# Will this change to a Trainium2 kernel pass its check?

The kernel runs 3 model parts in a row (gemma1b, dsv2, olmo1) on the 8 cores of one Trainium2 chip. It is written with Tile and Bass and kept as a source tree under src/, which a build step joins into one file. The check builds it, runs it in the instruction-level simulator with the race detector on, and compares the outputs with a reference. The source before the change passes.

## The change

~~~diff
--- a/src/common/setup.py
+++ b/src/common/setup.py
@@ -7,7 +7,8 @@
 AT = WEIGHT + 138496
 TEMPS = {
     "grow": (AT, [128, 128], BF16),
-    "grow0": (AT + 11520, [128, 128], BF16),
+    "norm": (AT + 11520, [128, 9], BF16),
+    "norm32": (AT + 11552, [128, 9], F32),
     "key1": (AT + 256, [128, 8, 48], I32),
     "late": (AT + 8448, [128, 2, 384], F32),
     "own": (AT + 3328, [128, 2, 128], BF16),
@@ -25,7 +26,7 @@
     return t
 def load_first(nc, ins, c, t):
     nc.scalar.preload_act_table_set(LOG_EXP)
-    nc.scalar.dma_start(t.grow0[:9, :], ins["gemma1b_g_a"].rearrange("(r d) -> r d", d=128))
+    nc.scalar.dma_start(t.norm[:], ins["gemma1b_g_a"].rearrange("(p k) -> p k", k=9))
     for name, (first, rows, _, _) in GAINS.items():
         if 0 < first < LATER:
             nc.scalar.dma_start(t.grow[first - 9 : first - 9 + rows, :], ins[name].rearrange("(r d) -> r d", d=128))
@@ -53,12 +54,6 @@
     for at, count, added, factor in [*GAINS.values(), (92, 2, 0.0, 1.0)]:
         if first <= at < last:
             dve.up(nc.vector.tensor_scalar(c.gain[:, at : at + count], got[:, at - first : at - first + count], added, factor, ALU.add, ALU.mult))
-def fill_norm(nc, lanes, arena, c, t):
-    bank = arena.banks[1]
-    with lanes.section("setup.norm", [c.ident, c.gain, t.grow0, bank]) as s:
-        rows = s.pe.up(nc.tensor.transpose(half(bank)[:, 0:9], t.grow0[:9, :], c.ident[:9, :9]))
-        nc.vector.wait_ge(s.pe.sem, rows)
-        gains(nc, s.dve, c, half(bank), 0, 9)
 def fill_first(nc, lanes, arena, c, t):
     b = arena.banks
     uses = [c.ident, c.gain, c.cos1, c.sin1, c.cosq, c.sinq, t.grow, t.own, t.query, b[0], b[2]]
--- a/src/gemma1b/entry.py
+++ b/src/gemma1b/entry.py
@@ -1,35 +1,36 @@
 from concourse import bass
 from src.common import norms
 from src.common.arena import half
-from src.common.consts import ALU, EPS, gain
+from src.common.consts import ALU, D1, EPS
 from src.gemma1b.config import OWN, TILES, TURN
 def load(nc, ins, m, pid):
     nc.sync.dma_start(m.xo[:OWN, :], ins["gemma1b_x"].rearrange("(j c) d -> c j d", c=8)[bass.ds(pid, 1), :, :].rearrange("o j d -> (o j) d"))
 def root(env, m):
     nc, lanes, c, b = env.nc, env.lanes, env.c, env.banks
-    with lanes.section("gemma.root", [m.xo, m.xt, m.sq, m.rs, c.ident, c.ident32, c.ones, c.eps, b[6], b[7]]) as s:
+    with lanes.section("gemma.root", [m.xo, m.sq, m.rs, c.ident, c.ident32, c.ones, c.eps, b[6], b[7]]) as s:
         pe, act, dve = s.pe, s.act, s.dve
         nc.vector.memset(c.ones[:], 1.0)
         for i, value in enumerate(EPS):
             nc.vector.memset(c.eps[:, i : i + 1], value)
         ident = dve.up(nc.vector.tensor_copy(c.ident[:], c.ident32[:]))
         nc.tensor.wait_ge(dve.sem, ident)
+        spread = m.xo[:OWN, :].rearrange("t (p k) -> t k p", k=TILES)
         for k in range(TILES):
-            last = nc.tensor.transpose(half(b[6])[:, 48 * k : 48 * k + 48], m.xo[:OWN, 128 * k : 128 * k + 128], c.ident[:OWN, :OWN])
+            last = nc.tensor.transpose(half(b[6])[:, 48 * k : 48 * k + 48], spread[:, k, :], c.ident[:OWN, :OWN])
         own = pe.up(last)
-        flat = lambda t: t[:].rearrange("p n t -> p (n t)")
         nc.scalar.wait_ge(pe.sem, own)
-        sq = act.up(norms.squares(nc, flat(m.sq), half(b[6])[:, 0:432]))
-        nc.vector.wait_ge(act.sem, sq)
-        dve.up(nc.vector.tensor_copy(flat(m.xt), half(b[6])[:, 0:432]))
+        sq = act.up(norms.squares(nc, m.sq[:].rearrange("p n t -> p (n t)"), half(b[6])[:, 0:432]))
         nc.tensor.wait_ge(act.sem, sq)
         total = pe.up(norms.total(nc, c.ones, b[7][:, :OWN], lambda k: m.sq[:, k, :], TILES))
         norms.root(nc, s, m.rs[:], b[7][:, :OWN], c.eps[:, 0:1], (pe, total))
-def run(env, m):
-    nc, lanes, c = env.nc, env.lanes, env.c
-    with lanes.section("gemma.entry", [m.xt, m.xg, m.rs, m.hmine, c.gain]) as s:
+def run(env, m, t):
+    nc, lanes, c, b = env.nc, env.lanes, env.c, env.banks
+    with lanes.section("gemma.entry", [m.xg, m.rs, m.hmine, t.norm, t.norm32, b[6]]) as s:
         dve = s.dve
-        xg = dve.up(nc.vector.tensor_tensor(m.xg[:], m.xt[:], norms.over_tokens(gain(c, "gemma1b_g_a"), OWN), ALU.mult))
+        got = dve.up(nc.vector.tensor_scalar(t.norm32[:], t.norm[:], 1.0, D1, ALU.add, ALU.mult))
+        nc.vector.wait_ge(dve.sem, got)
+        x = half(b[6])[:, 0:432].rearrange("p (n t) -> p n t", n=TILES)
+        xg = dve.up(nc.vector.tensor_tensor(m.xg[:], x, norms.over_tokens(t.norm32[:], OWN), ALU.mult))
         nc.vector.wait_ge(dve.sem, xg)
         halves = lambda ap: ap.rearrange("p n (s t) -> p s n t", s=2)
         for i in range(2):
@@ -40,4 +41,12 @@
         copies = pair(m.hmine[:, 0:2, :, :]).unsqueeze(1).to_broadcast([128, 2, 432])
         dve.up(nc.vector.tensor_copy(m.hmine[:, 2:6, :, :].rearrange("p (r s) n t -> p r (s n t)", r=2), copies))
         s.act.up(nc.scalar.copy(pair(m.hmine[:, 6:8, :, :]), pair(m.hmine[:, 0:2, :, :])))
+def residual(env, m):
+    nc, c, b = env.nc, env.c, env.banks
+    with env.lanes.section("gemma.residual", [m.xo, m.xt, c.ident, b[7]]) as s:
+        for k in range(TILES):
+            last = nc.tensor.transpose(half(b[7])[:, 48 * k : 48 * k + 48], m.xo[:OWN, 128 * k : 128 * k + 128], c.ident[:OWN, :OWN])
+        own = s.pe.up(last)
+        nc.vector.wait_ge(s.pe.sem, own)
+        s.dve.up(nc.vector.tensor_copy(m.xt[:].rearrange("p n t -> p (n t)"), half(b[7])[:, 0:432]))
 
--- a/src/gemma1b/layer.py
+++ b/src/gemma1b/layer.py
@@ -3,7 +3,8 @@
 def rows(env, name):
     return env.ins["gemma1b_" + name].rearrange("(k p) n -> p k n", p=128)
 def attention_loads(env, m):
-    return [[(w, rows(env, name))] for w, name in ((m.wk, "w_k"), (m.wv, "w_v"), (m.wq, "w_q"), (m.wo, "w_o"))]
+    runs = lambda name: env.ins["gemma1b_" + name].rearrange("(p k) n -> p k n", k=9)
+    return [[(m.wk, runs("w_k"))], [(m.wv, runs("w_v"))], [(m.wq, runs("w_q"))], [(m.wo, rows(env, "w_o"))]]
 def lift_loads(env, m):
     return [(m.gate, rows(env, "w_gate")), *pieces(m.up, rows(env, "w_up"), (3,))]
 def lower_loads(env, m):
--- a/src/schedule.py
+++ b/src/schedule.py
@@ -58,13 +58,13 @@
     stream.run(first)
     with Round(tc, [g.hq[:], g.kvall[:], g.ysums0[:], g.ysums1[:], g.hall0[:], g.hall1[:]]) as r:
         g_entry.root(env, g)
-        setup.fill_norm(nc, env.lanes, env.arena, env.c, t)
-        g_entry.run(env, g)
+        g_entry.run(env, g, t)
         r.scatter(0, g.hmine[:])
         setup.fill_first(nc, env.lanes, env.arena, env.c, t)
         g_keys.run(env, g)
         r.gather(1, g.kvo[:])
         setup.mask(nc, env.lanes, env.c, t)
+        g_entry.residual(env, g)
         g_queries.run(env, g)
         stream.gate()
         stream.batch(*wo)
~~~

## Review

The change lays the gemma1b_g_a gains out per partition, drops fill_norm, keeps x in bank 6 and moves the residual copy later. Where do the temporaries of src/common/setup.py lie, and do the new norm and norm32 tiles overlap a live one?

~~~text
$ cat -n src/common/setup.py | sed -n '1,80p'
1	import numpy as np
2	from concourse import bass, mybir
3	from src.common.arena import BF16, F32, WEIGHT, half
4	from src.common.consts import ALU, FAR, GAINS, LATER, LOG_EXP, ROWS
5	from src.common import tables
6	I32 = mybir.dt.int32
7	AT = WEIGHT + 138496
8	TEMPS = {
9	    "grow": (AT, [128, 128], BF16),
10	    "grow0": (AT + 11520, [128, 128], BF16),
11	    "key1": (AT + 256, [128, 8, 48], I32),
12	    "late": (AT + 8448, [128, 2, 384], F32),
13	    "own": (AT + 3328, [128, 2, 128], BF16),
14	    "query": (AT + 7424, [128, 2, 2, 128], BF16),
15	    "turns": (AT + 3840, [128, 256], F32),
16	    "grow2": (AT + 4864, [128, 128], BF16),
17	    "key2": (AT + 5120, [128, 8, 32], I32),
18	    "cs2": (AT + 6144, [128, 2, 2, 32], BF16),
19	    "cs2r": (AT + 6400, [128, 2, 2, 4, 32], BF16),
20	}
21	def place(nc, arena):
22	    t = arena.lay("setup", TEMPS)
23	    t.tables = nc.inline_tensor(np.concatenate([tables.identity(), tables.quarter_turn(32), tables.quarter_turn(64)], axis=1), "tables32")
24	    t.where = nc.inline_tensor(tables.positions(), "positions32")
25	    return t
26	def load_first(nc, ins, c, t):
27	    nc.scalar.preload_act_table_set(LOG_EXP)
28	    nc.scalar.dma_start(t.grow0[:9, :], ins["gemma1b_g_a"].rearrange("(r d) -> r d", d=128))
29	    for name, (first, rows, _, _) in GAINS.items():
30	        if 0 < first < LATER:
31	            nc.scalar.dma_start(t.grow[first - 9 : first - 9 + rows, :], ins[name].rearrange("(r d) -> r d", d=128))
32	def load_own(nc, ins, c, t, pid):
33	    for i, name in enumerate(("cos", "sin")):
34	        mine = ins["gemma1b_" + name].rearrange("(j c) d -> c j d", c=8)[bass.ds(pid, 1), :, :]
35	        nc.sync.dma_start(t.own[:48, i, :], mine.rearrange("o j d -> (o j) d"))
36	        tiles = ins["gemma1b_" + name].rearrange("(s k p) d -> s p k d", s=2, p=96)
37	        nc.sync.dma_start(t.query[:96, i, :, :], tiles[bass.ds(pid % 2, 1), :, :, :].rearrange("o p k d -> (o p) k d"))
38	    nc.sync.dma_start(c.pos[:, 2:6], t.where[:, bass.ds(pid * 4 + 2, 4)])
39	    nc.gpsimd.iota(t.key1[:], [[1, 8], [8, 48]], base=0, channel_multiplier=0)
40	def load_rest(nc, ins, c, t):
41	    nc.sync.dma_start(t.turns[:], t.tables[:, 128:384])
42	    nc.sync.dma_start(c.pos[:, 0:2], t.where[:, 0:2])
43	    for name, (first, rows, _, _) in GAINS.items():
44	        if first >= LATER:
45	            at = first - LATER
46	            nc.sync.dma_start(t.grow2[at : at + rows, :], ins[name].rearrange("(r d) -> r d", d=128))
47	    for row, name in ((92 - LATER, "olmo1_cos"), (93 - LATER, "olmo1_sin")):
48	        twice = ins[name][:, :].unsqueeze(1).to_broadcast([1, 2, 64])
49	        nc.sync.dma_start(t.grow2[row : row + 1, :].rearrange("p (r d) -> p r d", r=2), twice)
50	    for i, name in enumerate(("cos", "sin")):
51	        nc.sync.dma_start(t.cs2[:, i, :, :], ins["dsv2_" + name].rearrange("(q p) d -> p q d", p=128))
52	def gains(nc, dve, c, got, first, last):
53	    for at, count, added, factor in [*GAINS.values(), (92, 2, 0.0, 1.0)]:
54	        if first <= at < last:
55	            dve.up(nc.vector.tensor_scalar(c.gain[:, at : at + count], got[:, at - first : at - first + count], added, factor, ALU.add, ALU.mult))
56	def fill_norm(nc, lanes, arena, c, t):
57	    bank = arena.banks[1]
58	    with lanes.section("setup.norm", [c.ident, c.gain, t.grow0, bank]) as s:
59	        rows = s.pe.up(nc.tensor.transpose(half(bank)[:, 0:9], t.grow0[:9, :], c.ident[:9, :9]))
60	        nc.vector.wait_ge(s.pe.sem, rows)
61	        gains(nc, s.dve, c, half(bank), 0, 9)
62	def fill_first(nc, lanes, arena, c, t):
63	    b = arena.banks
64	    uses = [c.ident, c.gain, c.cos1, c.sin1, c.cosq, c.sinq, t.grow, t.own, t.query, b[0], b[2]]
65	    with lanes.section("setup", uses) as s:
66	        pe, act, dve = s.pe, s.act, s.dve
67	        count = LATER - 9
68	        rows = pe.up(nc.tensor.transpose(half(b[0])[:, 0:count], t.grow[:count, :], c.ident[:count, :count]))
69	        for i in range(2):
70	            last = nc.tensor.transpose(half(b[2])[:, 64 * i : 64 * i + 48], t.own[:48, i, :], c.ident[:48, :48])
71	            for k in range(2):
72	                at = 128 + 192 * i + 96 * k
73	                last = nc.tensor.transpose(half(b[2])[:, at : at + 96], t.query[:96, i, k, :], c.ident[:96, :96])
74	        own = pe.up(last)
75	        nc.scalar.wait_ge(pe.sem, own)
76	        nc.scalar.copy(c.cos1[:], half(b[2])[:, 0:48])
77	        nc.scalar.copy(c.sin1[:], half(b[2])[:, 64:112])
78	        nc.scalar.copy(c.cosq[:], half(b[2])[:, 128:320])
79	        act.up(nc.scalar.copy(c.sinq[:], half(b[2])[:, 320:512]))
80	        nc.vector.wait_ge(pe.sem, rows)
~~~

TEMPS puts late at AT+8448 through AT+11520 (2*384*4 bytes), so norm at AT+11520 (18 bytes) and norm32 at AT+11552 (36 bytes) stay within the 256 bytes of grow0. What order does the round in src/schedule.py give, and what follows gemma.root?

~~~text
$ cat -n src/schedule.py | sed -n '1,80p'
1	import src.dsv2.attn_out as d_attn_out
2	import src.dsv2.entry as d_entry
3	import src.dsv2.ffn as d_ffn
4	import src.dsv2.fold as d_fold
5	import src.dsv2.keys as d_keys
6	import src.dsv2.latent as d_latent
7	import src.dsv2.layer as d_layer
8	import src.dsv2.mix as d_mix
9	import src.dsv2.output as d_output
10	import src.dsv2.plan as d_plan
11	import src.dsv2.queries as d_queries
12	import src.dsv2.scores as d_scores
13	import src.gemma1b.attn_out as g_attn_out
14	import src.gemma1b.entry as g_entry
15	import src.gemma1b.ffn as g_ffn
16	import src.gemma1b.fold as g_fold
17	import src.gemma1b.keys as g_keys
18	import src.gemma1b.layer as g_layer
19	import src.gemma1b.mix as g_mix
20	import src.gemma1b.output as g_output
21	import src.gemma1b.plan as g_plan
22	import src.gemma1b.queries as g_queries
23	import src.gemma1b.scores as g_scores
24	import src.olmo1.cache as o_cache
25	import src.olmo1.entry as o_entry
26	import src.olmo1.layer as o_layer
27	import src.olmo1.mix as o_mix
28	import src.olmo1.output as o_output
29	import src.olmo1.plan as o_plan
30	import src.olmo1.scores as o_scores
31	import src.olmo1.token as o_token
32	from src.common import setup
33	from src.common.consts import GELU, LOG_EXP, SILU
34	from src.common.env import Env
35	from src.common.exchange import Round, on_rank0
36	def run(tc, ins, outs, stack):
37	    nc = tc.nc
38	    env = Env(tc, ins, stack)
39	    g = env.arena.lay("gemma", g_plan.TABLE)
40	    d = env.arena.lay("dsv2", d_plan.TABLE)
41	    o = env.arena.lay("olmo", o_plan.TABLE)
42	    t = setup.place(nc, env.arena)
43	    with tc.manual_schedule():
44	        gemma_attention(env, g, d, t)
45	        gemma_ffn(env, g, d)
46	        dsv2_attention(env, d, g, o)
47	        dsv2_out(env, d, g, o)
48	        dsv2_ffn(env, d, o)
49	        tail(env, g, d, o, outs)
50	def gemma_attention(env, g, d, t):
51	    nc, tc, stream = env.nc, env.tc, env.stream
52	    nc.sync.dma_start(env.c.ident32[:], t.tables[:, 0:128])
53	    setup.load_first(nc, env.ins, env.c, t)
54	    pid = nc.sync.partition_id()
55	    g_entry.load(nc, env.ins, g, pid)
56	    setup.load_own(nc, env.ins, env.c, t, pid)
57	    *first, wo = g_layer.attention_loads(env, g)
58	    stream.run(first)
59	    with Round(tc, [g.hq[:], g.kvall[:], g.ysums0[:], g.ysums1[:], g.hall0[:], g.hall1[:]]) as r:
60	        g_entry.root(env, g)
61	        setup.fill_norm(nc, env.lanes, env.arena, env.c, t)
62	        g_entry.run(env, g)
63	        r.scatter(0, g.hmine[:])
64	        setup.fill_first(nc, env.lanes, env.arena, env.c, t)
65	        g_keys.run(env, g)
66	        r.gather(1, g.kvo[:])
67	        setup.mask(nc, env.lanes, env.c, t)
68	        g_queries.run(env, g)
69	        stream.gate()
70	        stream.batch(*wo)
71	        lifts = g_layer.lift_loads(env, g)
72	        stream.run([load] for load in lifts[:2])
73	        setup.load_rest(nc, env.ins, env.c, t)
74	        g_scores.run(env, g)
75	        g_mix.run(env, g)
76	        r.scatter(2, g.yhead0[:])
77	        r.scatter(3, g.yhead1[:])
78	        g_attn_out.run(env, g)
79	        stream.gate()
80	        stream.batch(lifts[2])
~~~

Those lines show root (60), run (62), fill_first (64), g_keys (65), mask (67), g_queries (68) and g_scores (74) in that order; residual would stand between mask and g_queries. Which lines of src/ touch xt, xg, xo, sq, hmine or grow0 in any model?

~~~text
$ grep -rnE '\bm\.(xt|xg|xo|sq|hmine)\b|\bg\.(xt|xg|xo|sq|hmine)\b|grow0|fill_norm|gemma1b_g_a' src
src/olmo1/entry.py:6:    uses = [x, m.mean, m.cen, m.cg, m.sq, m.rs, m.h, c.ones, c.gain, c.eps, b[6], b[7]]
src/olmo1/entry.py:16:        sq = act.up(norms.squares(nc, m.sq[:], m.cen[:]))
src/olmo1/entry.py:20:        total = pe.up(norms.total(nc, c.ones, b[7][:, :OWN], lambda k: m.sq[:, k, :], TILES))
src/gemma1b/attn_out.py:6:    uses = [m.ysums0, m.ysums1, c.ident, m.sq, m.xg, m.rs, m.t, m.xt, m.x1, m.h20, m.h21, c.ones, c.gain, c.eps, b[6], b[7], b[5]]
src/gemma1b/attn_out.py:20:        sq = act.up(norms.squares(nc, halves(m.sq[:]), y))
src/gemma1b/attn_out.py:22:        total = pe.up(norms.total(nc, c.ones, b[7][:, :OWN], lambda k: m.sq[:, k, :], TILES))
src/gemma1b/attn_out.py:24:        gains = gain(c, "gemma1b_g_a2").unsqueeze(2).unsqueeze(3).to_broadcast([128, TILES, 2, TURN])
src/gemma1b/attn_out.py:25:        yg = dve.up(nc.vector.tensor_tensor(halves(m.xg[:]), y, gains, ALU.mult))
src/gemma1b/attn_out.py:29:        t = dve.up(nc.vector.tensor_tensor(m.t[:], m.xg[:], norms.over_tiles(m.rs[:], TILES), ALU.mult))
src/gemma1b/attn_out.py:31:        x1 = dve.up(nc.vector.tensor_tensor(m.x1[:], m.xt[:], m.t[:], ALU.add))
src/gemma1b/attn_out.py:33:        sq = act.up(norms.squares(nc, m.sq[:], m.x1[:]))
src/gemma1b/attn_out.py:35:        xg = dve.up(nc.vector.tensor_tensor(m.xg[:], m.x1[:], norms.over_tokens(gain(c, "gemma1b_g_m"), OWN), ALU.mult))
src/gemma1b/attn_out.py:37:        total = pe.up(norms.total(nc, c.ones, b[5][:, :OWN], lambda k: m.sq[:, k, :], TILES))
src/gemma1b/attn_out.py:44:            s.free(dve, dve.up(nc.vector.tensor_tensor(out[:], m.xg[:, a:z, :], norms.over_tiles(m.rs[:], z - a), ALU.mult)), out)
src/gemma1b/entry.py:7:    nc.sync.dma_start(m.xo[:OWN, :], ins["gemma1b_x"].rearrange("(j c) d -> c j d", c=8)[bass.ds(pid, 1), :, :].rearrange("o j d -> (o j) d"))
src/gemma1b/entry.py:10:    with lanes.section("gemma.root", [m.xo, m.xt, m.sq, m.rs, c.ident, c.ident32, c.ones, c.eps, b[6], b[7]]) as s:
src/gemma1b/entry.py:18:            last = nc.tensor.transpose(half(b[6])[:, 48 * k : 48 * k + 48], m.xo[:OWN, 128 * k : 128 * k + 128], c.ident[:OWN, :OWN])
src/gemma1b/entry.py:22:        sq = act.up(norms.squares(nc, flat(m.sq), half(b[6])[:, 0:432]))
src/gemma1b/entry.py:24:        dve.up(nc.vector.tensor_copy(flat(m.xt), half(b[6])[:, 0:432]))
src/gemma1b/entry.py:26:        total = pe.up(norms.total(nc, c.ones, b[7][:, :OWN], lambda k: m.sq[:, k, :], TILES))
src/gemma1b/entry.py:30:    with lanes.section("gemma.entry", [m.xt, m.xg, m.rs, m.hmine, c.gain]) as s:
src/gemma1b/entry.py:32:        xg = dve.up(nc.vector.tensor_tensor(m.xg[:], m.xt[:], norms.over_tokens(gain(c, "gemma1b_g_a"), OWN), ALU.mult))
src/gemma1b/entry.py:36:            got = dve.up(nc.vector.tensor_tensor(m.hmine[:, i, :, :], halves(m.xg[:])[:, i, :, :], norms.over_tiles(m.rs[:, TURN * i : TURN * i + TURN], TILES), ALU.mult))
src/gemma1b/entry.py:40:        copies = pair(m.hmine[:, 0:2, :, :]).unsqueeze(1).to_broadcast([128, 2, 432])
src/gemma1b/entry.py:41:        dve.up(nc.vector.tensor_copy(m.hmine[:, 2:6, :, :].rearrange("p (r s) n t -> p r (s n t)", r=2), copies))
src/gemma1b/entry.py:42:        s.act.up(nc.scalar.copy(pair(m.hmine[:, 6:8, :, :]), pair(m.hmine[:, 0:2, :, :])))
src/gemma1b/keys.py:6:    uses = [m.hmine, m.wk, m.wv, m.kprod, m.kraw, m.ksq, m.krs, m.kvo, c.ones, c.gain, c.eps, c.cos1, c.sin1, *b[:4]]
src/gemma1b/keys.py:12:                last = nc.tensor.matmul(b[part][:, :OWN], m.wk[:, k, 128 * part : 128 * part + 128], m.hmine[:, 0:2, k, :], start=k == 0, stop=k == TILES - 1)
src/gemma1b/keys.py:16:                last = nc.tensor.matmul(b[2][:, OWN * part : OWN * part + OWN], m.wv[:, k, 128 * part : 128 * part + 128], m.hmine[:, 0:2, k, :], start=k == 0, stop=k == TILES - 1)
src/schedule.py:61:        setup.fill_norm(nc, env.lanes, env.arena, env.c, t)
src/schedule.py:63:        r.scatter(0, g.hmine[:])
src/common/setup.py:10:    "grow0": (AT + 11520, [128, 128], BF16),
src/common/setup.py:28:    nc.scalar.dma_start(t.grow0[:9, :], ins["gemma1b_g_a"].rearrange("(r d) -> r d", d=128))
src/common/setup.py:56:def fill_norm(nc, lanes, arena, c, t):
src/common/setup.py:58:    with lanes.section("setup.norm", [c.ident, c.gain, t.grow0, bank]) as s:
src/common/setup.py:59:        rows = s.pe.up(nc.tensor.transpose(half(bank)[:, 0:9], t.grow0[:9, :], c.ident[:9, :9]))
src/common/consts.py:8:    "gemma1b_g_a": (0, 9, 1.0, D1), "gemma1b_g_a2": (9, 9, 1.0, D1), "gemma1b_g_m": (18, 9, 1.0, D1), "gemma1b_g_m2": (27, 9, 1.0, D1),
src/dsv2/attn_out.py:6:    uses = [m.sums0, m.sums1, m.x1, m.sq, m.xg, m.rs, m.h0, m.h1, c.y0t, c.ident, c.ones, c.gain, c.eps, b[6], b[7]]
src/dsv2/attn_out.py:19:        sq = act.up(norms.squares(nc, m.sq[:], m.x1[:]))
src/dsv2/attn_out.py:21:        xg = dve.up(nc.vector.tensor_tensor(m.xg[:], m.x1[:], norms.over_tokens(gain(c, "dsv2_g_m"), OWN), ALU.mult))
(48 lines in all)
~~~

xt is read in src/gemma1b/attn_out.py line 31 and wk, wv meet hmine in src/gemma1b/keys.py lines 12 and 16. Which lines define lanes, sections and arena placement?

~~~text
$ grep -rnE '^class |^def |^    def ' src/common
src/common/arena.py:5:class Arena:
src/common/arena.py:6:    def __init__(self, nc, stack):
src/common/arena.py:12:    def lay(self, prefix, table):
src/common/arena.py:21:def half(bank):
src/common/stream.py:1:class Stream:
src/common/stream.py:3:    def __init__(self, tc):
src/common/stream.py:7:    def tick(self):
src/common/stream.py:10:    def gate(self, ahead=False):
src/common/stream.py:12:    def batch(self, *loads):
src/common/stream.py:22:    def run(self, batches):
src/common/stream.py:25:def pieces(tensor, source, cuts, dst=None):
src/common/tables.py:2:def identity():
src/common/tables.py:4:def quarter_turn(half):
src/common/tables.py:12:def positions():
src/common/order.py:2:class Line:
src/common/order.py:3:    def __init__(self, sem):
src/common/order.py:5:    def up(self, ins):
src/common/order.py:9:class Section:
src/common/order.py:10:    def __init__(self, tc, name, sems, uses):
src/common/order.py:14:    def __enter__(self):
src/common/order.py:19:    def free(self, line, count, *tensors):
src/common/order.py:22:    def __exit__(self, *exc):
src/common/order.py:29:class Lanes:
src/common/order.py:31:    def __init__(self, tc):
src/common/order.py:34:    def section(self, name, uses):
src/common/setup.py:21:def place(nc, arena):
src/common/setup.py:26:def load_first(nc, ins, c, t):
src/common/setup.py:32:def load_own(nc, ins, c, t, pid):
src/common/setup.py:40:def load_rest(nc, ins, c, t):
src/common/setup.py:52:def gains(nc, dve, c, got, first, last):
src/common/setup.py:56:def fill_norm(nc, lanes, arena, c, t):
src/common/setup.py:62:def fill_first(nc, lanes, arena, c, t):
src/common/setup.py:82:def mask(nc, lanes, c, t):
src/common/setup.py:92:def fill_rest(nc, lanes, arena, c, t):
src/common/consts.py:36:def gain(c, name):
src/common/leave.py:2:def rows(nc, s, banks, ident, src, tokens, tiles, out, first=()):
src/common/env.py:5:class Env:
src/common/env.py:6:    def __init__(self, tc, ins, stack):
src/common/ffn.py:2:def lift(nc, s, banks, tiles, depth, gate, up, moving, act_fn, act, hidden, columns, split=0, tick=None):
src/common/ffn.py:5:    def products(bank, at, w, m, ks):
(65 lines in all)
~~~

What does src/gemma1b/entry.py order in root and run before the change, which semaphores do those use and which banks do they write?

~~~text
$ cat -n src/gemma1b/entry.py | sed -n '1,44p'
1	from concourse import bass
2	from src.common import norms
3	from src.common.arena import half
4	from src.common.consts import ALU, EPS, gain
5	from src.gemma1b.config import OWN, TILES, TURN
6	def load(nc, ins, m, pid):
7	    nc.sync.dma_start(m.xo[:OWN, :], ins["gemma1b_x"].rearrange("(j c) d -> c j d", c=8)[bass.ds(pid, 1), :, :].rearrange("o j d -> (o j) d"))
8	def root(env, m):
9	    nc, lanes, c, b = env.nc, env.lanes, env.c, env.banks
10	    with lanes.section("gemma.root", [m.xo, m.xt, m.sq, m.rs, c.ident, c.ident32, c.ones, c.eps, b[6], b[7]]) as s:
11	        pe, act, dve = s.pe, s.act, s.dve
12	        nc.vector.memset(c.ones[:], 1.0)
13	        for i, value in enumerate(EPS):
14	            nc.vector.memset(c.eps[:, i : i + 1], value)
15	        ident = dve.up(nc.vector.tensor_copy(c.ident[:], c.ident32[:]))
16	        nc.tensor.wait_ge(dve.sem, ident)
17	        for k in range(TILES):
18	            last = nc.tensor.transpose(half(b[6])[:, 48 * k : 48 * k + 48], m.xo[:OWN, 128 * k : 128 * k + 128], c.ident[:OWN, :OWN])
19	        own = pe.up(last)
20	        flat = lambda t: t[:].rearrange("p n t -> p (n t)")
21	        nc.scalar.wait_ge(pe.sem, own)
22	        sq = act.up(norms.squares(nc, flat(m.sq), half(b[6])[:, 0:432]))
23	        nc.vector.wait_ge(act.sem, sq)
24	        dve.up(nc.vector.tensor_copy(flat(m.xt), half(b[6])[:, 0:432]))
25	        nc.tensor.wait_ge(act.sem, sq)
26	        total = pe.up(norms.total(nc, c.ones, b[7][:, :OWN], lambda k: m.sq[:, k, :], TILES))
27	        norms.root(nc, s, m.rs[:], b[7][:, :OWN], c.eps[:, 0:1], (pe, total))
28	def run(env, m):
29	    nc, lanes, c = env.nc, env.lanes, env.c
30	    with lanes.section("gemma.entry", [m.xt, m.xg, m.rs, m.hmine, c.gain]) as s:
31	        dve = s.dve
32	        xg = dve.up(nc.vector.tensor_tensor(m.xg[:], m.xt[:], norms.over_tokens(gain(c, "gemma1b_g_a"), OWN), ALU.mult))
33	        nc.vector.wait_ge(dve.sem, xg)
34	        halves = lambda ap: ap.rearrange("p n (s t) -> p s n t", s=2)
35	        for i in range(2):
36	            got = dve.up(nc.vector.tensor_tensor(m.hmine[:, i, :, :], halves(m.xg[:])[:, i, :, :], norms.over_tiles(m.rs[:, TURN * i : TURN * i + TURN], TILES), ALU.mult))
37	        nc.vector.wait_ge(dve.sem, got)
38	        nc.scalar.wait_ge(dve.sem, got)
39	        pair = lambda ap: ap.rearrange("p s n t -> p (s n t)")
40	        copies = pair(m.hmine[:, 0:2, :, :]).unsqueeze(1).to_broadcast([128, 2, 432])
41	        dve.up(nc.vector.tensor_copy(m.hmine[:, 2:6, :, :].rearrange("p (r s) n t -> p r (s n t)", r=2), copies))
42	        s.act.up(nc.scalar.copy(pair(m.hmine[:, 6:8, :, :]), pair(m.hmine[:, 0:2, :, :])))
~~~

Before the change, line 23 in root made the vector engine wait on act.sem, and line 27 hands pe and total to norms.root. How does src/common/order.py count and release in a section and between sections?

~~~text
$ cat -n src/common/order.py | sed -n '1,50p'
1	ENGINES = ("pe", "act", "dve", "pool")
2	class Line:
3	    def __init__(self, sem):
4	        self.sem, self.n = sem, 0
5	    def up(self, ins):
6	        ins.then_inc(self.sem, 1)
7	        self.n += 1
8	        return self.n
9	class Section:
10	    def __init__(self, tc, name, sems, uses):
11	        self.tc, self.name, self.uses, self.done = tc, name, list(uses), {}
12	        self.lines = {e: Line(sems[e]) for e in ENGINES}
13	        self.early = set()
14	    def __enter__(self):
15	        self.pe, self.act, self.dve, self.pool = (self.lines[e] for e in ENGINES)
16	        self.ctx = self.tc.tile_critical(name=self.name, done=self.done)
17	        self.ctx.__enter__()
18	        return self
19	    def free(self, line, count, *tensors):
20	        self.done.setdefault((line.sem, count), []).extend(t[:] for t in tensors)
21	        self.early |= {id(t) for t in tensors}
22	    def __exit__(self, *exc):
23	        if exc[0] is None:
24	            last = [t[:] for t in self.uses if id(t) not in self.early]
25	            for line in self.lines.values():
26	                if line.n:
27	                    self.done.setdefault((line.sem, line.n), []).extend(last)
28	        return self.ctx.__exit__(*exc)
29	class Lanes:
30	    RING = 4
31	    def __init__(self, tc):
32	        self.tc, self.turn = tc, 0
33	        self.sets = [{e: tc.alloc_semaphore(f"lane_{e}{i}") for e in ENGINES} for i in range(self.RING)]
34	    def section(self, name, uses):
35	        sems = self.sets[self.turn % self.RING]
36	        self.turn += 1
37	        return Section(self.tc, name, sems, uses)
~~~

Which engines and semaphores do norms.squares, norms.total and norms.root use, and what does over_tokens do to a plain tile view?

~~~text
$ cat -n src/common/norms.py | sed -n '1,50p'
1	from src.common.consts import ACT, ALU
2	def squares(nc, out, src):
3	    return nc.scalar.activation(out, src, ACT.Square)
4	def total(nc, ones, bank, sq, tiles, per=None):
5	    for k in range(tiles):
6	        last = nc.tensor.matmul(bank, ones[:, :], sq(k), start=k == 0, stop=k == tiles - 1)
7	    return last
8	def root(nc, s, out, bank, bias, ready):
9	    line, count = ready
10	    nc.scalar.wait_ge(line.sem, count)
11	    log = s.act.up(nc.scalar.activation(out, bank, ACT.Ln, bias=bias))
12	    nc.scalar.wait_ge(s.act.sem, log)
13	    return s.act.up(nc.scalar.activation(out, out, ACT.Exp, scale=-0.5))
14	def over_tiles(ap, tiles):
15	    return ap.unsqueeze(1).to_broadcast([ap.shape[0], tiles, ap.shape[1]])
16	def over_tokens(ap, tokens):
17	    return ap.unsqueeze(2).to_broadcast([ap.shape[0], ap.shape[1], tokens])
~~~

The hazards are lane sets of RING 4 reused by shifted sections (order.py lines 30-36); xt written late; banks 6 and 7; norm tiles sharing bytes; feature order against wk, wv, wq and c.gain columns 0-8. The section counting in order.py shows semaphores shared by every fourth section. What do the docs say on critical sections?

~~~text
$ grep -rnE 'tile_critical|manual_schedule|sem_clear|cleared' docs
(library or docs, not printed)
~~~

In src/schedule.py scatter 0 takes hmine and gather 1 takes kvo. Where does src/common/exchange.py issue its waits?

~~~text
$ grep -rnE . src/common/exchange.py
1:from concourse import mybir
2:from concourse.libnrt import get_dma_mask_from_physical, logical_to_physical_core_id, PhysicalAddress
3:CHIP = [list(range(8))]
4:class Round:
5:    def __init__(self, tc, into):
6:        self.tc, self.into = tc, into
7:    def __enter__(self):
8:        self.ctx = self.tc.collective(replica_groups=CHIP, shared_outs=self.into, sems=len(self.into))
9:        self.cc = self.ctx.__enter__()
10:        return self
11:    def __exit__(self, *exc):
12:        return self.ctx.__exit__(*exc)
13:    def _send(self, i, mine, **how):
14:        count = self.cc.remote_dma_broadcast_einops(self.into[i], mine, remote_sem=self.cc.sems[i], **how)
15:        self.cc.wait_inc(self.cc.sems[i], count, acquire=[self.into[i]])
16:    def gather(self, i, mine, pattern="R p n t -> S p R n t"):
17:        self._send(i, mine, repeat=pattern)
18:    def scatter(self, i, mine, pattern="R p S n t -> S p R n t"):
19:        self._send(i, mine, rearrange=pattern)
20:    def to_rank0(self, i, mine, place):
21:        tc, cc, every = self.tc, self.cc, self.into[i]
22:        tc.nc.sync.dma_start(place(0), mine)
23:        for arm in tc.SwitchCoreId(engines=[mybir.EngineType.Pool], n=128):
24:            rank = arm.logical % 8
25:            if rank:
26:                pid, rid, mask = _route(arm, 0)
27:                cc.remote_dma(place(rank), mine, remote_sem=cc.sems[i], pid=pid, routing_id=rid, dma_engine_mask=mask)
28:            else:
29:                phys = [logical_to_physical_core_id(arm.logical + r, arm.node_id_4) for r in range(8)]
30:                total = sum(get_dma_mask_from_physical(p, phys[0]).bit_count() for p in phys[1:])
31:                cc.wait_inc(cc.sems[i], total, acquire=[every])
32:def _route(arm, rank):
33:    phys = logical_to_physical_core_id(arm.logical - arm.logical % 8 + rank, arm.node_id_4)
34:    to = PhysicalAddress.from_phys(phys, node_id=arm.node_id_4)
35:    return to.pnc, to.rid, get_dma_mask_from_physical(int(arm) % 128, phys)
36:def on_rank0(tc, body):
37:    for arm in tc.SwitchCoreId(engines=[mybir.EngineType.SP], n=128):
38:        if arm.logical % 8 == 0:
39:            body()
~~~

The docs search pointed to docs/trainium-docs/programming-models/02-tile.md lines 118-176. What does later code wait for after a section with done, and how do reused semaphores behave?

~~~text
$ cat -n docs/trainium-docs/programming-models/02-tile.md | sed -n '114,182p'
(library or docs, not printed)
~~~

For a section with done=, 02-tile.md says that where later code needs a listed tile after the body, Tile makes it wait for the listed value; that the count of a listed semaphore runs on from section to section within one context, and the body's own wait_ge on it is raised by what it had reached at entry; and that the kernel itself has to order the instructions of the body against each other. Which lines of src/ use hq, wq, wk, wv, or slice c.gain, whose columns 0-8 stay unwritten?

~~~text
$ grep -rnE '\.(hq|wq|wk|wv)\b|c\.gain\[|gain\(c|m\.xo\b|g\.xt' src
src/olmo1/layer.py:8:        "qkv": [(m.wq, rows("w_q")), (m.wk, rows("w_k")), (m.wv, rows("w_v"))],
src/olmo1/token.py:5:    uses = [m.hall, m.wq, m.wk, m.wv, m.qk, m.turned, m.qr, m.vt, m.prod, c.turn64, c.gain, c.ones32, *b[:4]]
src/olmo1/token.py:8:        for i, w in enumerate((m.wq, m.wk, m.wv)):
src/olmo1/token.py:24:        t = dve.up(nc.vector.tensor_scalar(m.turned[:], b[2][:, : 2 * PAIRS], c.gain[:, 93:94], None, ALU.mult))
src/olmo1/token.py:27:        t = dve.up(nc.vector.scalar_tensor_tensor(m.qr[:], b[0][:, : 2 * PAIRS], c.gain[:, 92:93], m.turned[:], ALU.mult, ALU.add))
src/olmo1/entry.py:18:        cg = dve.up(nc.vector.tensor_tensor(m.cg[:], m.cen[:], norms.over_tokens(gain(c, "olmo1_g_a"), OWN), ALU.mult))
src/gemma1b/queries.py:6:    uses = [m.hq, m.wq, m.qprod, m.qraw, m.qsq, m.qrs, m.qt, c.ones, c.gain, c.eps, c.cosq, c.sinq, b[5], b[6], b[7]]
src/gemma1b/queries.py:11:                last = nc.tensor.matmul(b[5 + part][:, :Q], m.wq[:, k, 128 * part : 128 * part + 128], m.hq[:, :, k, :], start=k == 0, stop=k == TILES - 1)
src/gemma1b/queries.py:18:        counts, raws = heads.leave(nc, s, m.qsq, m.qraw, lo, hi, gain(c, "gemma1b_g_qn"), ready)
src/gemma1b/layer.py:6:    return [[(w, rows(env, name))] for w, name in ((m.wk, "w_k"), (m.wv, "w_v"), (m.wq, "w_q"), (m.wo, "w_o"))]
src/gemma1b/fold.py:21:        gained = dve.up(nc.vector.tensor_tensor(yg, y, norms.over_tokens(gain(c, "gemma1b_g_m2"), t), ALU.mult))
src/gemma1b/attn_out.py:24:        gains = gain(c, "gemma1b_g_a2").unsqueeze(2).unsqueeze(3).to_broadcast([128, TILES, 2, TURN])
src/gemma1b/attn_out.py:35:        xg = dve.up(nc.vector.tensor_tensor(m.xg[:], m.x1[:], norms.over_tokens(gain(c, "gemma1b_g_m"), OWN), ALU.mult))
src/gemma1b/entry.py:7:    nc.sync.dma_start(m.xo[:OWN, :], ins["gemma1b_x"].rearrange("(j c) d -> c j d", c=8)[bass.ds(pid, 1), :, :].rearrange("o j d -> (o j) d"))
src/gemma1b/entry.py:10:    with lanes.section("gemma.root", [m.xo, m.xt, m.sq, m.rs, c.ident, c.ident32, c.ones, c.eps, b[6], b[7]]) as s:
src/gemma1b/entry.py:18:            last = nc.tensor.transpose(half(b[6])[:, 48 * k : 48 * k + 48], m.xo[:OWN, 128 * k : 128 * k + 128], c.ident[:OWN, :OWN])
src/gemma1b/entry.py:32:        xg = dve.up(nc.vector.tensor_tensor(m.xg[:], m.xt[:], norms.over_tokens(gain(c, "gemma1b_g_a"), OWN), ALU.mult))
src/gemma1b/keys.py:6:    uses = [m.hmine, m.wk, m.wv, m.kprod, m.kraw, m.ksq, m.krs, m.kvo, c.ones, c.gain, c.eps, c.cos1, c.sin1, *b[:4]]
src/gemma1b/keys.py:12:                last = nc.tensor.matmul(b[part][:, :OWN], m.wk[:, k, 128 * part : 128 * part + 128], m.hmine[:, 0:2, k, :], start=k == 0, stop=k == TILES - 1)
src/gemma1b/keys.py:16:                last = nc.tensor.matmul(b[2][:, OWN * part : OWN * part + OWN], m.wv[:, k, 128 * part : 128 * part + 128], m.hmine[:, 0:2, k, :], start=k == 0, stop=k == TILES - 1)
src/gemma1b/keys.py:20:        counts, raws = heads.leave(nc, s, m.ksq, m.kraw, lo, hi, gain(c, "gemma1b_g_kn"), ready)
src/schedule.py:59:    with Round(tc, [g.hq[:], g.kvall[:], g.ysums0[:], g.ysums1[:], g.hall0[:], g.hall1[:]]) as r:
src/common/setup.py:55:            dve.up(nc.vector.tensor_scalar(c.gain[:, at : at + count], got[:, at - first : at - first + count], added, factor, ALU.add, ALU.mult))
src/common/consts.py:36:def gain(c, name):
src/common/consts.py:38:    return c.gain[:, first : first + rows]
src/dsv2/latent.py:21:        lg = dve.up(nc.vector.tensor_tensor(m.latg[:], y, norms.over_tokens(gain(c, "dsv2_g_c"), OWN), ALU.mult))
src/dsv2/queries.py:5:    with lanes.section("dsv2.queries", [m.hall0, m.hall1, m.wq, m.wqr, m.q, m.t, c.turn32, c.cos2, c.sin2, *b[:4]]) as s:
src/dsv2/queries.py:13:                    w = m.wqr[:, k, :] if n == 2 else m.wq[:, k, 192 * n : 192 * n + 128]
src/dsv2/layer.py:5:    loads = {name: (w, rows(env, name)) for w, name in ((m.wkv, "w_kv"), (m.wq, "w_q"), (m.lift, "w_lift"))}
src/dsv2/layer.py:10:    with env.lanes.section("dsv2.pack", [m.wq, m.wkv, m.wqr, m.wkr]) as s:
src/dsv2/layer.py:13:        q = m.wq[:].rearrange("p k (h e) -> p k h e", h=2)[:, :, :, 128:192]
src/dsv2/attn_out.py:21:        xg = dve.up(nc.vector.tensor_tensor(m.xg[:], m.x1[:], norms.over_tokens(gain(c, "dsv2_g_m"), OWN), ALU.mult))
src/dsv2/entry.py:8:        g = gain(c, "dsv2_g_a")
~~~

In these lines c.gain is sliced by name, with gemma1b_g_a at src/gemma1b/entry.py line 32 alone, by columns 92 and 93 in src/olmo1/token.py, and by at and count in setup.py line 55; hq with wq meets at queries.py line 11.

## Verdict

1. The change maps feature 9p+k to partition p, tile k for x, g_a, wk, wv and wq, drops fill_norm, reads x from bank 6 and fills xt later.
2. Values: keys.py 12 and 16 and queries.py 11 contract equal (p, k) pairs; the scatter pattern (exchange.py 18) keeps p and n. Squares summed over partitions and tiles are order-free. The load of wo and the layout of xt stay as they were. The gain searches showed g_a columns read in entry.py 32 alone.
3. Memory: late ends at AT+8448+3072 = AT+11520; norm ends at AT+11538, norm32 spans AT+11552 to AT+11588.
4. Bank 6 lost the vector engine's wait on Square. Tile waits for all listed root values; PE's last count, total, itself follows Square. No bank collision.
5. Bank 7: residual and queries both list it, so residual waits for root's Ln and queries for the copy.
6. Lanes: RING is 4; residual replaces norm, so queries keeps its set. Each count is raised by its own engine, and Tile adds entry counts. Residual follows keys on PE and mask on DVE: no cycle seen.
7. Norm32's inner read waits on got. Open: the nine-element stride of the transposes and reference shapes, likely harmless. The heaviest risk was bank 6, and it closes.

Forecast: passes.

## The check

~~~text
tile_stack_gemma1b_dsv2_olmo1.py: 49 modules, 1647 lines
Relative error of output 0 in the simulator: 5.005e-03
Relative error of output 1 in the simulator: 6.580e-03
Relative error of output 2 in the simulator: 7.499e-03
1 passed
~~~

## What the pass rests on

The changed kernel passed, with relative errors 5.005e-03, 6.580e-03 and 7.499e-03. The candidate is the vector engine's wait on the transposes in residual. Which engine does the last work of keys in src/common/heads.py?

~~~text
$ cat -n src/common/heads.py | sed -n '1,60p'
1	from src.common.consts import ACT, ALU
2	from src.common.norms import root
3	def leave(nc, s, sq, raw, lo, hi, gains, ready):
4	    squared, raws = [], []
5	    for i, bank in enumerate((lo, hi)):
6	        nc.scalar.wait_ge(s.pe.sem, ready[i])
7	        squared.append(s.act.up(nc.scalar.activation(sq[:, i, :], bank, ACT.Square)))
8	        raws.append(s.act.up(nc.scalar.activation(raw[:, i, :], bank, ACT.Copy, scale=gains[:, i : i + 1])))
9	    return squared, raws
10	def totals(nc, s, ones, bank, sq, counts):
11	    for i in range(2):
12	        nc.tensor.wait_ge(s.act.sem, counts[i])
13	        last = nc.tensor.matmul(bank, ones[:, :], sq[:, i, :], start=i == 0, stop=i == 1)
14	    return s.pe.up(last)
15	def turn(nc, s, lo, hi, cos, sin, prod, counts):
16	    dve = s.dve
17	    nc.vector.wait_ge(s.act.sem, counts[0])
18	    dve.up(nc.vector.tensor_tensor(prod(0), lo, cos, ALU.mult))
19	    dve.up(nc.vector.tensor_tensor(prod(1), lo, sin, ALU.mult))
20	    nc.vector.wait_ge(s.act.sem, counts[1])
21	    first = dve.up(nc.vector.tensor_tensor(prod(2), hi, sin, ALU.mult))
22	    second = dve.up(nc.vector.tensor_tensor(prod(3), hi, cos, ALU.mult))
23	    nc.vector.wait_ge(dve.sem, first)
24	    dve.up(nc.vector.tensor_tensor(prod(0), prod(0), prod(2), ALU.subtract))
25	    nc.vector.wait_ge(dve.sem, second)
26	    return dve.up(nc.vector.tensor_tensor(prod(1), prod(1), prod(3), ALU.add))
27	def finish(nc, s, out, prod, rs, bank, total_count, last, eps):
28	    dve = s.dve
29	    nc.vector.wait_ge(s.act.sem, root(nc, s, rs, bank, eps, (s.pe, total_count)))
30	    nc.vector.wait_ge(dve.sem, last)
31	    for i in range(2):
32	        count = dve.up(nc.vector.tensor_tensor(out[:, i, :], prod(i), rs, ALU.mult))
33	    return count
~~~

Removing the wait would leave bank 7 written by the tensor engine and read by the vector engine with no order. What do the docs say the race detector reports for such PSUM pairs?

~~~text
$ grep -rnE 'RaceCondition|race detector' docs
(library or docs, not printed)
~~~

Which waits does src/gemma1b/entry.py now hold in root, run and residual?

~~~text
$ grep -rnE 'wait_ge|\.up\(|last =|section\(' src/gemma1b/entry.py
10:    with lanes.section("gemma.root", [m.xo, m.sq, m.rs, c.ident, c.ident32, c.ones, c.eps, b[6], b[7]]) as s:
15:        ident = dve.up(nc.vector.tensor_copy(c.ident[:], c.ident32[:]))
16:        nc.tensor.wait_ge(dve.sem, ident)
19:            last = nc.tensor.transpose(half(b[6])[:, 48 * k : 48 * k + 48], spread[:, k, :], c.ident[:OWN, :OWN])
20:        own = pe.up(last)
21:        nc.scalar.wait_ge(pe.sem, own)
22:        sq = act.up(norms.squares(nc, m.sq[:].rearrange("p n t -> p (n t)"), half(b[6])[:, 0:432]))
23:        nc.tensor.wait_ge(act.sem, sq)
24:        total = pe.up(norms.total(nc, c.ones, b[7][:, :OWN], lambda k: m.sq[:, k, :], TILES))
28:    with lanes.section("gemma.entry", [m.xg, m.rs, m.hmine, t.norm, t.norm32, b[6]]) as s:
30:        got = dve.up(nc.vector.tensor_scalar(t.norm32[:], t.norm[:], 1.0, D1, ALU.add, ALU.mult))
31:        nc.vector.wait_ge(dve.sem, got)
33:        xg = dve.up(nc.vector.tensor_tensor(m.xg[:], x, norms.over_tokens(t.norm32[:], OWN), ALU.mult))
34:        nc.vector.wait_ge(dve.sem, xg)
37:            got = dve.up(nc.vector.tensor_tensor(m.hmine[:, i, :, :], halves(m.xg[:])[:, i, :, :], norms.over_tiles(m.rs[:, TURN * i : TURN * i + TURN], TILES), ALU.mult))
38:        nc.vector.wait_ge(dve.sem, got)
39:        nc.scalar.wait_ge(dve.sem, got)
42:        dve.up(nc.vector.tensor_copy(m.hmine[:, 2:6, :, :].rearrange("p (r s) n t -> p r (s n t)", r=2), copies))
43:        s.act.up(nc.scalar.copy(pair(m.hmine[:, 6:8, :, :]), pair(m.hmine[:, 0:2, :, :])))
46:    with env.lanes.section("gemma.residual", [m.xo, m.xt, c.ident, b[7]]) as s:
48:            last = nc.tensor.transpose(half(b[7])[:, 48 * k : 48 * k + 48], m.xo[:OWN, 128 * k : 128 * k + 128], c.ident[:OWN, :OWN])
49:        own = s.pe.up(last)
50:        nc.vector.wait_ge(s.pe.sem, own)
51:        s.dve.up(nc.vector.tensor_copy(m.xt[:].rearrange("p n t -> p (n t)"), half(b[7])[:, 0:432]))
~~~

The finish helper shows keys ending on the vector engine (heads.py 29-32), after PE's total; line 206 of the psum page says that the simulator's race detector reports unordered accesses of two engines to the same bank and quadrant. Does line 50 of entry.py alone order the transposes before the copy into xt?

Line 50 of src/gemma1b/entry.py makes the vector engine wait until the nine transposes of residual have filled bank 7 before it copies them to xt, the tile that attn_out.py line 31 adds. Tile adds no waits between the instructions of one section body, and the vector engine's waits in keys and mask reach no further than PE's total of keys, before residual. Without line 50, the PE writes and the DVE read of bank 7 have no order, so the race detector should refuse the run.

~~~diff
--- a/src/gemma1b/entry.py
+++ b/src/gemma1b/entry.py
@@ -47,6 +47,5 @@
         for k in range(TILES):
             last = nc.tensor.transpose(half(b[7])[:, 48 * k : 48 * k + 48], m.xo[:OWN, 128 * k : 128 * k + 128], c.ident[:OWN, :OWN])
         own = s.pe.up(last)
-        nc.vector.wait_ge(s.pe.sem, own)
         s.dve.up(nc.vector.tensor_copy(m.xt[:].rearrange("p n t -> p (n t)"), half(b[7])[:, 0:432]))
 
~~~

Likely a data race: the build should succeed, and the race detector should report an unordered pair on bank 7 (PsumBankConflict or RaceCondition) between a PE transpose in residual and the DVE copy into xt.

~~~text
tile_stack_gemma1b_dsv2_olmo1.py: 49 modules, 1646 lines
E   concourse.bass_interp.WorkerRaceCondition: Worker process crashed during simulation: 1 (exit code 1), 2 (exit code 1), 3 (exit code 1), 4 (exit code 1), 5 (exit code 1), 6 (exit code 1), 7 (exit code 1), 8 (exit code 1)
E   Worker 1 raised bass_rust.PsumBankConflict: PSUM bank conflict (core 0): DVE READ(bank7) and the earlier PE WRITE(bank7) both use PSUM bank 7, partitions 0-31, and nothing orders them: the earlier instruction is PE instruction #72 and engine DVE is only synchronized with PE instructions through #63. Two engines may not access one 2048-byte PSUM bank within the same 32-partition quadrant at the same time, reads included and whether or not their bytes overlap (here partitions 0-127 on PE and 0-127 on DVE): the bank is one single-ported RAM per partition and the hardware does not arbitrate. On trn2 the NEFF runs to completion and NRT reports TRAINIUM_NC_ERROR_TYPE_PSUM_COLLISION (NRT_EXEC_COMPLETED_WITH_ERR, code 1004), a colliding read can return corrupted data and a colliding Activation or DVE write is mostly dropped; measured for every pairing of a PE write, an Activation read or write and a DVE read or write in one block, clean across quadrants and across banks. Order the two with a semaphore wait, or put them on different banks. (neuron-cc's scheduler fences such pairs, in a pa
E   Prior Instruction I-475 :  PE Matmult out=[dt.bfloat16@bank7_set+384:[[1024, 128], [1, 48]]] in=[dt.bfloat16@timed_kernel/const_ident_94_set:[[128, 48], [1, 48]], dt.bfloat16@timed_kernel/gemma_xo_119_set+1024:[[1152, 48], [1, 128]]] start_tensor_calc=True stop_tensor_calc=True is_transpose=True tile_size=(64, 128) tile_position=(0, 0)  update:S[lane_pe1]++1 layer=timed_kernel
E   Current Instruction I-476 : DVE TensorCopy wait:S[lane_dve1]>=5 out=[dt.float32@timed_kernel/gemma_xt_120_set:[[432, 128], [1, 432]]] in=[dt.bfloat16@bank7_set:[[1024, 128], [1, 432]]]  update:S[lane_dve1]++1 layer=timed_kernel
E   Prior WRITE AP: PhysicalAccessPattern(ap=[[1024, 128], [1, 48]], offset=384, dtype=dt.bfloat16, dynamic_ap_info=None, memref='bank7', memsetref='bank7_set', shape_register=None, bass_ap=None)
E   Current READ AP: PhysicalAccessPattern(ap=[[1024, 128], [1, 432]], offset=0, dtype=dt.bfloat16, dynamic_ap_info=None, memref='bank7', memsetref='bank7_set', shape_register=None, bass_ap=None)
E   Prior Instruction Traceback:
E     File "test_sim_stack_gemma1b_dsv2_olmo1.py", line 1161, in test_tile_stack_gemma1b_dsv2_olmo1
E       _rtest()
E     File "test_sim_stack_gemma1b_dsv2_olmo1.py", line 867, in test_tile_stack_gemma1b_dsv2_olmo1
E       _ret = tile_stack_gemma1b_dsv2_olmo1_kernel(tc, ins, outs)
E     File "src/main.py:17, in tile_stack_gemma1b_dsv2_olmo1_kernel
E       schedule__run(tc, {name: ap for name, ap in ins.items()}, outs, stack)
E     File "src/schedule.py:44, in schedule__run
E       schedule__gemma_attention(env, g, d, t)
E     File "src/schedule.py:67, in schedule__gemma_attention
E       gemma1b_entry__residual(env, g)
E     File "src/gemma1b/entry.py:48, in gemma1b_entry__residual
E       last = nc.tensor.transpose(common_arena__half(b[7])[:, 48 * k : 48 * k + 48], m.xo[:gemma1b_config__OWN, 128 * k : 128 * k + 128], c.ident[:gemma1b_config__OWN, :gemma1b_config__OWN])
E   Current Instruction Traceback:
E     File "test_sim_stack_gemma1b_dsv2_olmo1.py", line 1161, in test_tile_stack_gemma1b_dsv2_olmo1
E       _rtest()
E     File "test_sim_stack_gemma1b_dsv2_olmo1.py", line 867, in test_tile_stack_gemma1b_dsv2_olmo1
E       _ret = tile_stack_gemma1b_dsv2_olmo1_kernel(tc, ins, outs)
E     File "src/main.py:17, in tile_stack_gemma1b_dsv2_olmo1_kernel
E       schedule__run(tc, {name: ap for name, ap in ins.items()}, outs, stack)
E     File "src/schedule.py:44, in schedule__run
E       schedule__gemma_attention(env, g, d, t)
E     File "src/schedule.py:67, in schedule__gemma_attention
E       gemma1b_entry__residual(env, g)
E     File "src/gemma1b/entry.py:50, in gemma1b_entry__residual
E       s.dve.up(nc.vector.tensor_copy(m.xt[:].rearrange("p n t -> p (n t)"), common_arena__half(b[7])[:, 0:432]))
E   (The other workers' errors are in this exception's `raised`, and on stderr.)
1 failed
~~~

## Why

In src/gemma1b/entry.py, residual transposes xo into bank 7 on PE, and line 50 makes DVE wait on the section's PE semaphore before it copies the bank to xt. The changed kernel passed. With line 50 alone removed, worker 1 raised PsumBankConflict: PE instruction #72, a transpose of line 48, wrote bank 7, while DVE was synchronized with PE only through #63. The runs do not isolate the other parts of the change: the shared 9p+k feature order of x, norm, wk, wv and wq, or bank 6 in entry's list, from which DVE now reads x.

In these versions, where one section transposes xo into a bank and DVE copies it to xt, a DVE wait covering the transposes held (on the Square that followed them before the change, on PE's count after it), and the copy without one failed.

Read before the verdict: src/common/setup.py:1-80, src/schedule.py:1-80, src/gemma1b/entry.py:1-44, src/common/order.py:1-50, src/common/norms.py:1-50, docs/trainium-docs/programming-models/02-tile.md:114-182.
